# Will this change to a Trainium2 kernel pass its check?

The kernel runs 3 model parts in a row (amd135, samvit, qwen05) on the 8 cores of one Trainium2 chip. It is written with Tile and Bass and kept as a source tree under src/, which a build step joins into one file. The check builds it, runs it in the instruction-level simulator with the race detector on, and compares the outputs with a reference. The source before the change passes.

## The change

~~~diff
--- a/src/samvit/plan.py
+++ b/src/samvit/plan.py
@@ -22,6 +22,7 @@
         b("y", (P, D), BF16, HIDDEN, "q.out"),
         *(b(f"yall{i}", (P, CORES - 1, hi - lo), BF16, qkv, "q.out") for i, (lo, hi) in enumerate(column_groups(D))),
         b("mixed", (P, D), BF16, attn, merge),
+        *(b(f"dbg{i}", (P, 8), BF16, qkv, "q.out") for i in range(5)),
         b("mixT", (P, CHUNKS, P), BF16, merge),
         b("ast", (P, 64), F32, attn),
         b("qT", (P, CHUNKS, P), BF16, qkv, attn),
--- a/src/samvit/qkv.py
+++ b/src/samvit/qkv.py
@@ -9,16 +9,23 @@
     a = env.arena
     col = lambda n: lambda c: env.columns["s"].col(n, c)
     kT, v = (a["s.kT0"], a["s.kT1"]), (a["s.v0"], a["s.v1"])
+    def mark(i, src):
+        talk.send(f"m{i}", lambda r: [(0, a[f"s.dbg{i}"][:8], src)] if r == 1 else [])
+        talk.arrive_at_root([(f"m{i}", 2, [a[f"s.dbg{i}"][:]])])
+    mark(0, xb[:8, 760:768])
     hT, _ = norm.ln_features(env, "s.n1", xb, col("g_a"), col("b_a"), EPS, (6, 7))
     beside()
     env.residual.restart(xb[:])
     env.residual.settle()
     give()
+    mark(1, hT[:8, 5, :8])
     ps = {n: _project(env, n, hT, bank) for n, bank in (("k", 0), ("v", 2))}
     _biased(env, "k", ps["k"], a["s.k.sb"])
+    mark(2, a["s.k.sb"][:8, 760:768])
     transpose_plain(env, "s.psT_k", 6, a["s.k.sb"], kT[0][:], CHUNKS, "act")
     talk.send("k", lambda r: [(r ^ 1, kT[1][:], kT[0][:])], WHOLE)
     _biased(env, "v", ps["v"], v[0])
+    mark(3, v[0][:8, 760:768])
     talk.send("v", lambda r: [(r ^ 1, v[1][:], v[0][:])], WHOLE)
     ready(env, ACT.Exp)
     ps["q"] = _project(env, "q", hT, 4)
--- a/src/schedule.py
+++ b/src/schedule.py
@@ -100,8 +100,8 @@
         return amd_ffn.run(env, l, talk, out, window["hidden"], lambda: extras(env, "hidden"))
 def sam_and_qwen(env, sam, qwen, left):
     a = env.arena
-    names = ("s.kT1", "s.v1", "s.other.hT", "s.back", "a.yall", "s.yall0", "s.yall1", "e.rows", "e.res", "e.parts", "q.all", "q.parts", "q.rows2")
-    sends = ("k", "v", "hT", "y", "y0", "rows", "res", "eparts", "y1.0", "y1.1", "all", "parts", "rows2")
+    names = ("s.kT1", "s.v1", "s.other.hT", "s.back", "a.yall", *(f"s.dbg{i}" for i in range(5)), "s.yall0", "s.yall1", "e.rows", "e.res", "e.parts", "q.all", "q.parts", "q.rows2")
+    sends = (*(f"m{i}" for i in range(5)), "k", "v", "hT", "y", "y0", "rows", "res", "eparts", "y1.0", "y1.1", "all", "parts", "rows2")
     with env.exchange.open([a[n] for n in names], sends) as talk:
         y0 = lambda: handover.rows_to_root(talk, "y0", a["a.y"][:], a["a.yall"])
         sam_qkv.run(env, talk, a["a.y"], left, y0, lambda: env.columns["q"].turn(3))
~~~

## Review

The diff adds five dbg tiles, sends m0 to m4 and a helper mark in src/samvit/qkv.py that is called for indexes 0 to 3 in the hunks shown. Starting from that hunk, what surrounds the mark calls in qkv.py, and how are talk.send, talk.arrive_at_root and the tiles kT0, v0 and xb used there before the change?

~~~text
$ cat -n src/samvit/qkv.py | sed -n '1,60p'
1	from src.common import norm
2	from src.common.activate import ready
3	from src.common.env import ACT, ALU, F32, P
4	from src.common.matmul import project
5	from src.common.routes import WHOLE
6	from src.common.transpose import transpose_plain
7	from src.samvit.config import CHUNKS, D, EPS
8	def run(env, talk, xb, beside, give, meanwhile):
9	    a = env.arena
10	    col = lambda n: lambda c: env.columns["s"].col(n, c)
11	    kT, v = (a["s.kT0"], a["s.kT1"]), (a["s.v0"], a["s.v1"])
12	    hT, _ = norm.ln_features(env, "s.n1", xb, col("g_a"), col("b_a"), EPS, (6, 7))
13	    beside()
14	    env.residual.restart(xb[:])
15	    env.residual.settle()
16	    give()
17	    ps = {n: _project(env, n, hT, bank) for n, bank in (("k", 0), ("v", 2))}
18	    _biased(env, "k", ps["k"], a["s.k.sb"])
19	    transpose_plain(env, "s.psT_k", 6, a["s.k.sb"], kT[0][:], CHUNKS, "act")
20	    talk.send("k", lambda r: [(r ^ 1, kT[1][:], kT[0][:])], WHOLE)
21	    _biased(env, "v", ps["v"], v[0])
22	    talk.send("v", lambda r: [(r ^ 1, v[1][:], v[0][:])], WHOLE)
23	    ready(env, ACT.Exp)
24	    ps["q"] = _project(env, "q", hT, 4)
25	    _biased(env, "q", ps["q"], a["s.q.sb"])
26	    transpose_plain(env, "s.psT_q", 7, a["s.q.sb"], a["s.qT"][:], CHUNKS, "act")
27	    meanwhile()
28	    talk.wait("k", WHOLE, [kT[1][:]])
29	    talk.wait("v", WHOLE, [v[1][:]])
30	def _project(env, n, hT, bank):
31	    ps = env.arena.banks(f"s.ps_{n}", bank, [P, D], F32)
32	    project(env, ps, hT, [env.stream.get(f"s.w_{n}")])
33	    env.stream.free(f"s.w_{n}")
34	    return ps
35	def _biased(env, n, ps, out):
36	    env.dve.tensor_tensor(out=out[:], in0=ps[:], in1=env.arena[f"s.b_{n}"][:], op=ALU.add)
~~~

Lines 8 to 29 of src/samvit/qkv.py show send and wait but no arrive_at_root before the change; xb is read by residual.restart and hT feeds the projections. The diff calls mark for 0 to 3, while m4 and dbg4 are also listed. From talk.send and arrive_at_root in the diff: where are they and exchange.open defined, and who else uses arrive_at_root?

~~~text
$ grep -rnE 'arrive_at_root|def send|def open|exchange\.open|class Exchange|class Talk|def wait|Exchange\(|Arena\(' src
src/qwen05/output.py:5:def send(env, talk):
src/qwen05/output.py:17:    talk.arrive_at_root([("rows2", CORES * abs(BESIDE), [rows[:]])], last=True)
src/schedule.py:41:    env.arena = a = Arena(sbuf, psum, bufs, STAGES, LIMIT)
src/schedule.py:43:    env.exchange = Exchange(env)
src/schedule.py:92:    with env.exchange.open(targets, (*(("n", "nst") if l else ()), "k", "v", "q", "mix0", "mix1", "hT", "st", "y")) as talk:
src/schedule.py:105:    with env.exchange.open([a[n] for n in names], sends) as talk:
src/schedule.py:126:        talk.arrive_at_root([handover.rows_at_root(a["a.yall"], "y0")])
src/schedule.py:137:        talk.arrive_at_root([handover.rows_at_root(a[f"s.yall{i}"], f"y1.{i}") for i in range(2)])
src/common/flow.py:14:    def wait(self, engine, *marks):
src/common/stream.py:46:    def open(self, loads, gate=None, thin=False):
src/common/exchange.py:19:class Talk:
src/common/exchange.py:25:    def send(self, name, moves, width=PAIR, last=False):
src/common/exchange.py:34:    def arrive_at_root(self, waits, last=False):
src/common/exchange.py:52:    def wait(self, name, n, acquire):
src/common/exchange.py:54:class Exchange:
src/common/exchange.py:58:    def open(self, outs, names):
~~~

The grep points to src/common/exchange.py lines 19 to 58 for Talk.send, Talk.arrive_at_root, Talk.wait and Exchange.open, and to src/schedule.py lines 126 and 137 and src/qwen05/output.py line 17 for the other calls of arrive_at_root. How do send and arrive_at_root count, on which core do they wait, and what do they do with semaphores and tile acquisition?

~~~text
$ cat -n src/common/exchange.py | sed -n '1,80p'
1	from contextlib import contextmanager
2	from concourse import bass
3	from src.common.env import CORES
4	from src.common.routes import PAIR, arms, engines
5	GROUP = [list(range(CORES))]
6	PORT = 4
7	TARGETS = 4
8	def transfers(rank, to, lanes, dst, src, end):
9	    out, rows = [], src.shape[0] // len(lanes)
10	    assert rows % PORT == 0, (src.shape, lanes)
11	    for i, e in enumerate(lanes):
12	        pieces = []
13	        for k in range(rows // PORT):
14	            first = rows * i + PORT * ((k + rank + to) % (rows // PORT))
15	            group = slice(first, first + PORT)
16	            pieces.append(([bass.Src(src[group])], [end(dst[group])]))
17	        out.append(bass.RemoteDMATransfer(dma_engine_mask=1 << e, pieces=pieces))
18	    return out
19	class Talk:
20	    def __init__(self, env, cc, names):
21	        self.env, self.cc = env, cc
22	        self.arrive = dict(zip(names, cc.sems))
23	        self.local, self.spread = cc.sems[len(names) :]
24	        self.sent = []
25	    def send(self, name, moves, width=PAIR, last=False):
26	        self.sent.append((moves, abs(width)))
27	        for rank, places in arms(self.env):
28	            sem = name(rank) if callable(name) else name
29	            out = [self._transfers(sem, rank, to, places[to], width, dst, src) for to, dst, src in moves(rank)]
30	            for k in range(0, len(out), TARGETS):
31	                self.cc.remote_dma_fused([t for ts in out[k : k + TARGETS] for t in ts], local_sem=self.local)
32	            if last:
33	                self._wait_for_reads(rank)
34	    def arrive_at_root(self, waits, last=False):
35	        for rank, _ in arms(self.env):
36	            if last:
37	                self._wait_for_reads(rank)
38	            for name, count, acquire in waits if rank == 0 else []:
39	                self.wait(name, count, acquire)
40	    def _wait_for_reads(self, rank):
41	        done = [(width, src) for moves, width in self.sent for _, _, src in moves(rank)]
42	        if done:
43	            self.cc.wait_inc(self.local, sum(w for w, _ in done), acquire_for_writing=[s for _, s in done], block_collective=True)
44	    def _transfers(self, name, rank, to, at, width, dst, src):
45	        end = lambda ap: bass.Dst(ap, rid=at.rid, pnc=at.pnc, write_sem=self.arrive[name].sem)
46	        return transfers(rank, to, engines(rank, to, width), dst, src, end)
47	    def gather(self, name, dst, src, pattern):
48	        cc = self.cc
49	        n = cc.remote_dma_broadcast_einops(dst, src, remote_sem=self.arrive[name], repeat=pattern, local_sem=self.spread)
50	        cc.wait_inc(self.spread, self.env.pool.remote_dma_broadcast_local_sem_inc, acquire_for_writing=[src], block_collective=True)
51	        self.wait(name, n, [dst])
52	    def wait(self, name, n, acquire):
53	        self.cc.wait_inc(self.arrive[name], n, acquire=acquire)
54	class Exchange:
55	    def __init__(self, env):
56	        self.env = env
57	    @contextmanager
58	    def open(self, outs, names):
59	        args = dict(replica_groups=GROUP, sems=len(names) + 2, shared_outs=[o[:] for o in outs], alternate_barrier_sems=True)
60	        with self.env.tc.collective(**args) as cc:
61	            yield Talk(self.env, cc, names)
~~~

Lines 25 to 46 show send issuing, in the arm of each rank, fused DMAs for the moves of that rank with one shared local semaphore, and reads waited for through a last flag (lines 32 and 37); root waits come from line 39 on arrive. Hazards: sources xb, hT, s.k.sb, s.v0 overwritten early; dbg tiles sharing bytes; root waits blocking. Following the plan.py hunk: where do s.k.sb and its neighbours live?

~~~text
$ cat -n src/samvit/plan.py | sed -n '1,60p'
1	from src.common import columns
2	from src.common.arena import Buf
3	from src.common.env import BF16, CORES, F32, P
4	from src.common.matmul import column_groups
5	from src.samvit.config import CHUNKS, D, FH, HEADS
6	STAGES = ["s.qkv", "s.attn", "s.merge", "s.ffn"]
7	LOADED, TURNED = "a0.attn", "a1.qkv"
8	HIDDEN, DOWN = "q.attn", "q.merge"
9	def buffers():
10	    b = lambda n, shape, dtype, first, last=None: Buf("s." + n, shape, dtype, first, last or first)
11	    qkv, attn, merge, ffn = STAGES
12	    return [
13	        *columns.buffers("s", LOADED, TURNED, ffn),
14	        *columns.buffers("eb", "a0.qkv", TURNED, ffn),
15	        *_early(),
16	        b("b_rows", (1, 5 * D + FH), BF16, LOADED, "a0.ffn"),
17	        *(b(f"b_{n}", (P, D), BF16, "a0.ffn", last) for n, last in (("q", qkv), ("k", qkv), ("v", qkv), ("o", merge), ("down", ffn))),
18	        b("b_up", (P, FH), BF16, "a0.ffn", HIDDEN),
19	        b("table", (32, HEADS, 480), BF16, "setup", "a0.qkv"),
20	        b("flips", (32, 4, 32), BF16, "a0.qkv"),
21	        b("bias", (P, HEADS, 2, P), BF16, "a0.qkv", attn),
22	        b("y", (P, D), BF16, HIDDEN, "q.out"),
23	        *(b(f"yall{i}", (P, CORES - 1, hi - lo), BF16, qkv, "q.out") for i, (lo, hi) in enumerate(column_groups(D))),
24	        b("mixed", (P, D), BF16, attn, merge),
25	        b("mixT", (P, CHUNKS, P), BF16, merge),
26	        b("ast", (P, 64), F32, attn),
27	        b("qT", (P, CHUNKS, P), BF16, qkv, attn),
28	        *(b(f"{n}.sb", (P, D), BF16, qkv) for n in "qk"),
29	        *(b(f"kT{i}", (P, CHUNKS, P), BF16, qkv, ("q.out", attn)[i]) for i in range(2)),
30	        *(b(f"v{i}", (P, D), BF16, qkv, ("q.out", attn)[i]) for i in range(2)),
31	        *(b(f"low{i}", (P, 2, 256), F32, attn) for i in range(3)),
32	        *(b(f"probs{i}", (P, 2, 256), BF16, attn) for i in range(2)),
33	        *(b(f"pT{i}", (P, 4, P), BF16, attn) for i in range(2)),
34	        *(x for n, s in (("n1", qkv), ("n2", ffn)) for x in (b(n + ".xn", (P, D), BF16, s), b(n + ".hT", (P, CHUNKS, P), BF16, s, "q.out" if n == "n2" else s), b(n + ".stats", (P, 16), F32, s))),
35	        b("other.hT", (P, CHUNKS, P), BF16, qkv, HIDDEN),
36	        *(b(f"hid{i}T", (P, FH // P, P), BF16, ffn, DOWN) for i in range(2)),
37	        *(b(f"pre{i}", (P, 512), F32, ffn, HIDDEN) for i in range(2)),
38	        *(b(f"hid{i}", (P, 512), BF16, ffn, HIDDEN) for i in range(3)),
39	        b("there", (P, D), F32, HIDDEN, "q.out"),
40	        b("back", (P, D), F32, qkv, DOWN),
41	    ]
42	def _early():
43	    b = lambda n, shape, dtype, first="s.ffn", last="q.in": Buf("e." + n, shape, dtype, first, last)
44	    return [
45	        b("h", (P, CHUNKS, 16), BF16, last="q.out"),
46	        b("rows", (P, CHUNKS, 16), BF16, "s.qkv"),
47	        b("xs", (P, CORES, CHUNKS, 2), F32, last="q.out"),
48	        b("res", (P, CHUNKS, 2), F32, "s.qkv"),
49	        b("pre", (P, 3, 16), F32),
50	        b("hid", (P, 3, 16), BF16),
51	        b("part", (P, CORES, CHUNKS, 2), F32, last="q.out"),
52	        b("parts", (P, CORES, CHUNKS, 2), F32, "s.qkv"),
53	        b("y", (P, CHUNKS, 2), BF16, "q.in"),
54	    ]
~~~

Lines 25 to 46 of src/common/exchange.py show that a sent source is waited for through line 43 with a last flag. Following the schedule.py hunk with names, sends and sam_qkv.run: in which order do the sends and the arrivals at lines 126 and 137 of this window stand?

~~~text
$ cat -n src/schedule.py | sed -n '84,143p'
84	        env.columns["s"].turn(5)
85	        env.columns["e"].turn(5)
86	        warm(env, 6, 4)
87	    elif stage == "attention":
88	        qwen_setup.inputs(env)
89	def amd_layer(env, l, window, out, extras):
90	    partner = ("n1T", "nst1") if l else ()
91	    targets = [env.arena[f"a{l}.{n}"] for n in (*partner, "v", "qT", "kT", "mixed0", "mixed1", "h1T", "fst1", "back")]
92	    with env.exchange.open(targets, (*(("n", "nst") if l else ()), "k", "v", "q", "mix0", "mix1", "hT", "st", "y")) as talk:
93	        values = amd_qkv.run(env, l, talk, lambda: extras(env, "sends"))
94	        extras(env, "arrivals")
95	        env.stream.hold(values[:, 0, :])
96	        env.stream.open(window["attention"])
97	        extras(env, "attention")
98	        amd_attention.run(env, l, talk)
99	        amd_merge.run(env, l, window["merge"])
100	        return amd_ffn.run(env, l, talk, out, window["hidden"], lambda: extras(env, "hidden"))
101	def sam_and_qwen(env, sam, qwen, left):
102	    a = env.arena
103	    names = ("s.kT1", "s.v1", "s.other.hT", "s.back", "a.yall", "s.yall0", "s.yall1", "e.rows", "e.res", "e.parts", "q.all", "q.parts", "q.rows2")
104	    sends = ("k", "v", "hT", "y", "y0", "rows", "res", "eparts", "y1.0", "y1.1", "all", "parts", "rows2")
105	    with env.exchange.open([a[n] for n in names], sends) as talk:
106	        y0 = lambda: handover.rows_to_root(talk, "y0", a["a.y"][:], a["a.yall"])
107	        sam_qkv.run(env, talk, a["a.y"], left, y0, lambda: env.columns["q"].turn(3))
108	        env.stream.hold(a["s.v1"][:, :P])
109	        env.stream.open(sam["attention"])
110	        sam_merge.add_bias(env)
111	        sam_attention.run(env)
112	        sam_merge.run(env)
113	        ffn, early = Ffn(env, talk), Early(env, talk)
114	        early.pick_residual()
115	        warm(env, 3, 3)
116	        ffn.norm()
117	        early.give_rows(a["s.n2.hT"][:])
118	        ffn.share()
119	        early.give_residual()
120	        env.stream.open(sam["early"], thin=True)
121	        ffn.do("P0 A0 P1")
122	        early.up()
123	        ffn.do("F0 A1")
124	        early.down()
125	        ffn.do("P2 F1 A2 P3 F2 A3 P4")
126	        talk.arrive_at_root([handover.rows_at_root(a["a.yall"], "y0")])
127	        early.arrive(qwen_inputs.residual(env))
128	        fill = lambda slot: ffn.do(FILL.get(slot, ""))
129	        first = qwen_qkv.run(env, fill)
130	        env.stream.open(qwen["input"], first)
131	        qwen_attention.run(env, fill)
132	        qwen_merge.run(env, talk, fill)
133	        env.stream.hold(a["q.all"][:, 0, :].bitcast(BF16))
134	        handover.store(env, a["a.y"][:], a["a.yall"], env.outs[0])
135	        qwen_ffn.run(env)
136	        qwen_output.send(env, talk)
137	        talk.arrive_at_root([handover.rows_at_root(a[f"s.yall{i}"], f"y1.{i}") for i in range(2)])
138	        for i, (lo, hi) in enumerate(column_groups(SAM_D)):
139	            handover.store(env, a["s.y"][:, lo:hi], a[f"s.yall{i}"], env.outs[1][:, lo:hi])
140	        qwen_output.run(env, talk)
~~~

Lines 29, 30 and 34 of src/samvit/plan.py keep sent kT0, v0 and n2.hT until q.out, but lines 34 and 28 end n1.hT and s.k.sb at s.qkv, although the diff sends both. Line 126 of src/schedule.py comes well after the marks. Following src/common/exchange.py lines 32, 37 and the Arena of schedule.py line 41: which calls set last, and where do Arena, PAIR, WHOLE, engines and arms stand?

~~~text
$ grep -rnE 'last=True|class Arena|class Buf|PAIR|WHOLE|BESIDE|def engines|def arms|LIMIT' src
src/main.py:3:ALL, PAIRS, PAIR = ("core_a", "core_b", "hbm"), ("core_a", "core_b"), "hbm"
src/main.py:5:    spec = {f"amd135_{n}": (PAIRS, None) for n in ("x", "cos", "sin")}
src/main.py:6:    spec |= {f"amd135_w_{n}": (None, None, PAIR) for n in "qkv"}
src/main.py:7:    spec |= {"amd135_w_gate": (None, None, PAIR), "amd135_w_up": (None, None, PAIR), "amd135_w_down": (None, PAIR, None)}
src/main.py:8:    spec |= {"samvit_w_up": (None, PAIR), "samvit_b_up": (PAIR,), "samvit_w_down": (PAIR, None)}
src/qwen05/output.py:2:from src.common.routes import ASIDE, BESIDE
src/qwen05/output.py:13:    talk.send("rows2", lambda r: [(0, rows[:, r], mine[:])], BESIDE)
src/qwen05/output.py:17:    talk.arrive_at_root([("rows2", CORES * abs(BESIDE), [rows[:]])], last=True)
src/samvit/early.py:2:from src.common.routes import PAIR, cores
src/samvit/early.py:30:        self.talk.wait(name, PAIR, [dst[:]])
src/samvit/early.py:58:        self.talk.wait("eparts", CORES * PAIR, [self.parts[:]])
src/samvit/attention.py:7:PAIRS = HEADS // 2
src/samvit/attention.py:11:        super().__init__(env, PAIRS, TURNS)
src/samvit/attention.py:51:            m = accumulate(self.env, self.o[:, h, :], [(pT[:, 2 * i + b, :], self.v[b][:, h * E : (h + 1) * E]) for b in range(2)], last=True)
src/samvit/attention.py:58:        for p in range(PAIRS):
src/samvit/attention.py:65:        self.go("mix", PAIRS - 1)
src/samvit/qkv.py:5:from src.common.routes import WHOLE
src/samvit/qkv.py:20:    talk.send("k", lambda r: [(r ^ 1, kT[1][:], kT[0][:])], WHOLE)
src/samvit/qkv.py:22:    talk.send("v", lambda r: [(r ^ 1, v[1][:], v[0][:])], WHOLE)
src/samvit/qkv.py:28:    talk.wait("k", WHOLE, [kT[1][:]])
src/samvit/qkv.py:29:    talk.wait("v", WHOLE, [v[1][:]])
src/schedule.py:34:LIMIT = 206 * 1024
src/schedule.py:41:    env.arena = a = Arena(sbuf, psum, bufs, STAGES, LIMIT)
src/schedule.py:42:    env.stream = Stream(env, a.top, LIMIT - a.top)
src/common/handover.py:2:from src.common.routes import PAIR
src/common/handover.py:6:    return name, (CORES - 1) * PAIR, [gathered[:]]
src/common/arena.py:9:class Buf:
src/common/arena.py:38:class Arena:
src/common/routes.py:5:PAIR, WHOLE = 2, 16
src/common/routes.py:6:BESIDE, ASIDE = -4, -2
src/common/routes.py:13:def engines(me, to, width):
src/common/routes.py:15:    if width == PAIR:
src/common/routes.py:17:    if width == BESIDE:
src/common/routes.py:21:    assert width == WHOLE and me // 4 == to // 4
src/common/routes.py:23:def arms(env):
src/common/ffn.py:3:from src.common.routes import WHOLE
src/common/ffn.py:6:    talk.send(name, lambda r: [(r ^ 1, theirs, mine)], WHOLE, last=last)
src/common/ffn.py:7:    talk.wait(name, WHOLE, [theirs])
src/common/exchange.py:4:from src.common.routes import PAIR, arms, engines
src/common/exchange.py:25:    def send(self, name, moves, width=PAIR, last=False):
(47 lines in all)
~~~

PAIR is 2 in src/common/routes.py line 5, equal to the count in mark. Line 17 of src/qwen05/output.py sets last in the closing arrival; common/ffn.py line 6 passes one through. Schedule.py lines 41 and 42 give Stream what lies above a.top. How does the Arena of src/common/arena.py place tiles, release them at the end of their last stage, and order a successor after a DMA reading the source?

~~~text
$ cat -n src/common/arena.py | sed -n '1,80p'
1	from dataclasses import dataclass
2	from src.common.env import BANK, BF16
3	ALIGN, BURST = 32, 256
4	SMALL = 1536
5	def aligned(n, size):
6	    a = BURST if size >= BURST else ALIGN
7	    return -(-n // a) * a
8	@dataclass(frozen=True)
9	class Buf:
10	    name: str
11	    shape: tuple
12	    dtype: object
13	    first: str
14	    last: str
15	    @property
16	    def bytes(self):
17	        n = 2 if self.dtype == BF16 else 4
18	        for d in self.shape[1:]:
19	            n *= d
20	        return aligned(n, n)
21	def place(bufs, stages):
22	    at = {s: i for i, s in enumerate(stages)}
23	    end = lambda b: at[b.last] + (b.bytes <= SMALL)
24	    done, offsets = [], {}
25	    for b in sorted(bufs, key=lambda b: -b.bytes):
26	        lo, hi = at[b.first], end(b)
27	        assert lo <= hi, b
28	        alive = sorted((offsets[o.name], o.bytes) for o in done if at[o.first] <= hi and lo <= end(o))
29	        start = 0
30	        for o, size in alive:
31	            if start + b.bytes <= o:
32	                break
33	            start = max(start, aligned(o + size, b.bytes))
34	        assert b.name not in offsets, b.name
35	        offsets[b.name] = start
36	        done.append(b)
37	    return offsets, aligned(max(offsets[b.name] + b.bytes for b in bufs), BURST)
38	class Arena:
39	    def __init__(self, sbuf, psum, bufs, stages, limit):
40	        self.sbuf, self.psum = sbuf, psum
41	        self.bufs = {b.name: b for b in bufs}
42	        self.offsets, self.top = place(bufs, stages)
43	        self.limit = limit
44	        self.tiles = {}
45	        self.count = 0
46	    def __getitem__(self, name):
47	        if name not in self.tiles:
48	            b = self.bufs[name]
49	            self.tiles[name] = self.sbuf.tile(list(b.shape), b.dtype, name=name.replace(".", "_"), offset=self.offsets[name])
50	        return self.tiles[name]
51	    def at(self, name, shape, dtype, offset):
52	        assert offset >= self.top, (name, offset, self.top)
53	        return self.sbuf.tile(list(shape), dtype, name=name.replace(".", "_"), offset=offset)
54	    def banks(self, name, first, shape, dtype):
55	        self.count += 1
56	        return self.psum.tile(list(shape), dtype, name=f"{name.replace('.', '_')}_{self.count}", offset=first * BANK)
~~~

Lines 22 to 37 of src/common/arena.py place by stages; lines 4 and 23 add a stage for tiles up to 1536 bytes; nothing there orders a successor after a DMA. Tiles n1.hT and s.k.sb may therefore be overlaid from s.merge on. Following remote_dma_fused and acquire_for_writing in exchange.py lines 31 and 43: what does the library say about a sent source before its wait?

~~~text
$ grep -rnE 'acquire_for_writing|def remote_dma_fused|def collective|shared_outs|class .*Collective|local_sem\b.*(read|src|wait)' lib/concourse
(library or docs, not printed)
~~~

The grep in lib/concourse points to open_sends.py lines 2 and 654, on sends whose local semaphore is still open, and to tile.py lines 603 to 644, where the ordering of sources is said to need an explicit wait. The root waits, the placement and the open sources remain. At open_sends.py from line 1: which writers into a sent source are rejected?

~~~text
$ cat -n lib/concourse/open_sends.py | sed -n '1,60p'
(library or docs, not printed)
~~~

Lines 1 to 6 of open_sends.py concern resets of descriptor rings while sends are open, not overwrites of a source, so it does not show the rule for writers; whether the added sends cause a reset is open. The earlier grep points to tile.py lines 603 to 644. What do those lines order for a source between its send and its later wait, and for unused shared outputs?

~~~text
$ cat -n lib/concourse/tile.py | sed -n '603,682p'
(library or docs, not printed)
~~~

Lines 632 to 645 of tile.py say that Tile does not follow the completion of a send counted on local_sem, and that the kernel has to announce it by a wait naming the sources; they do not settle unused outputs. In this window that wait is the closing one, after stages that may overlay n1.hT and s.k.sb. What do the docs say of an overlapping tile when an older tile is still used later, and of the size of the semaphore ring?

~~~text
$ grep -rnE '[Rr]elease.*(overlap|slot|last|tile)|overlap.*(tile|offset|wait)|[Dd]eadlock|offset=|ring of|collective sem|max.*sems' docs
(library or docs, not printed)
~~~

Lines 48 and 246 of docs/trainium-docs/programming-models/02-tile.md say that a tile placed with offset= waits, at its first write, for earlier-written tiles that it overlaps, and that the release of a tile depends on its accessors; the ring size did not appear and stays open. Line 43 of src/common/exchange.py is a late accessor of n1.hT and s.k.sb. In lines 44 to 66 of 02-tile.md, for which users of the older tile does an overlapping write wait?

~~~text
$ cat -n docs/trainium-docs/programming-models/02-tile.md | sed -n '44,66p'
(library or docs, not printed)
~~~

Line 48 of 02-tile.md answers for the last use: the first write of a tile placed with offset= waits for that of each tile written earlier on bytes it shares. The closing wait of exchange.py line 43 names n1.hT and s.k.sb on rank 1, while the plan frees their bytes earlier. Exact overlay offsets, the semaphore ring size and descriptor resets stay open. Does the check end in a deadlock?

## Verdict

1. The change adds dbg0 to dbg4, semaphores m0 to m4 and four sends from rank 1 to rank 0, whose sources are xb, hT, s.k.sb and v0.
2. Counts: PAIR is 2 (routes.py line 5) and mark waits for 2. exchange.py lines 26 and 41 to 43 add each width to the closing local wait. This matches, if engines gives two lanes, which was not read.
3. Root waits: in the order printed, rank 1 waits for nothing from rank 0 between its marks (qkv.py lines 28 and 29 follow them), so these waits show no cycle.
4. Sources: before, plan.py lines 29, 30 and 34 kept kT0, v0 and n2.hT until q.out. n1.hT and s.k.sb end at s.qkv; at 1536 bytes, if CHUNKS is 6 and D 768, arena.py lines 4 and 23 add only s.attn. Later tiles, such as mixT or those of s.ffn, likely take their bytes; the offsets were not computed.
5. Send reads are tracked by local_sem, and the wait naming the sources is exchange.py line 43, reached with last, as in output.py line 17. It is a use of n1.hT and s.k.sb. Per 02-tile.md line 48 an overlaying tile's first write waits for that last use, while the closing wait stands behind work that needs the overlaying tile. That is a cycle, and weighs most.
6. Still open: semaphore ring size, descriptor resets, exact placement of dbg tiles. They weigh less.

Forecast: deadlock.

## The check

~~~text
tile_stack_amd135_samvit_qwen05.py: 51 modules, 1991 lines
E   concourse.bass_interp.DeadlockException: Deadlock detected!
E   Tile e_xs_7569 (needed by I-7774, InstTensorTensor from src/samvit/early.py:26) is waiting for a slot of tag 'offset=73216 bytes=384 bufs=1 align_bytes=32' of pool 'arena' (bufs=1); live tiles on the bytes of that tag's free slots: s_k_sb_6956.
E   If tiles on the same bytes must be live at the same time, give one of them other bytes, for example with offset= or a larger ring window.
Core 0 deadlocked waiting for tile slot e_xs_7569 (space=SB, bytes=49152, tag=Some("offset=73216 bytes=384 bufs=1 align_bytes=32_arena_95")) in I-7774
(cores stuck: [0]; every core's waits and its program are in check.log)
1 failed
~~~

## Finding the cause

The check ended in a deadlock: e_xs at offset 73216 waits for s_k_sb, whose closing wait is a later use. n1.hT, also sent, ends at s.qkv in plan.py line 35. A cure could prolong both tiles, if the arena and the stream have room. From Stream(env, a.top, LIMIT - a.top) in schedule.py line 42: where do the stream and arena lines that use this size stand?

~~~text
$ grep -rnE 'a\.top|arena\.top|LIMIT|class Stream|self\.size|self\.room|self\.base|self\.ring|STAGES|k\.sb|n1\.hT' src
src/qwen05/plan.py:7:STAGES = ["q.in", "q.qkv", "q.attn", "q.merge", "q.ffn", "q.out"]
src/samvit/plan.py:6:STAGES = ["s.qkv", "s.attn", "s.merge", "s.ffn"]
src/samvit/plan.py:11:    qkv, attn, merge, ffn = STAGES
src/samvit/qkv.py:23:    _biased(env, "k", ps["k"], a["s.k.sb"])
src/samvit/qkv.py:24:    mark(2, a["s.k.sb"][:8, 760:768])
src/samvit/qkv.py:25:    transpose_plain(env, "s.psT_k", 6, a["s.k.sb"], kT[0][:], CHUNKS, "act")
src/schedule.py:33:STAGES = ["setup", *amd_plan.STAGES, *sam_plan.STAGES, *qwen_plan.STAGES]
src/schedule.py:34:LIMIT = 206 * 1024
src/schedule.py:39:    bufs = [Buf("x", (P, D), F32, "setup", "q.merge"), *consts.buffers(STAGES[-1]), *root.buffers("setup", STAGES[-1])]
src/schedule.py:41:    env.arena = a = Arena(sbuf, psum, bufs, STAGES, LIMIT)
src/schedule.py:42:    env.stream = Stream(env, a.top, LIMIT - a.top)
src/common/stream.py:24:class Stream:
src/common/stream.py:26:        self.env, self.base, self.size = env, base, size
src/common/stream.py:38:            if head + n <= self.size:
src/common/stream.py:53:                tile = self.env.arena.at(load.name, load.shape, BF16, self.base + start)
src/amd135/plan.py:5:STAGES = [f"a{l}.{s}" for l in range(LAYERS) for s in ("qkv", "attn", "merge", "ffn")]
~~~

The check's message names e_xs and s_k_sb, and src/schedule.py line 42 gives the weight stream the space above a.top. The place of the stream was named by the grep for def open at src/common/stream.py line 46. How does the stream use its start and size, and what happens if a higher top leaves it less room?

~~~text
$ cat -n src/common/stream.py | sed -n '1,80p'
1	from collections import deque
2	from dataclasses import dataclass
3	from src.common.arena import aligned
4	from src.common.env import BF16, P
5	from src.common.order import after
6	from src.common.routes import cores
7	DEPTH = 8
8	LANDED = 16
9	@dataclass(frozen=True)
10	class Load:
11	    name: str
12	    shape: tuple
13	    source: object
14	    home: str = None
15	    queues: tuple = ("sp",)
16	    @property
17	    def bytes(self):
18	        n = 2
19	        for d in self.shape[1:]:
20	            n *= d
21	        return aligned(n, n)
22	def matrix(name, w):
23	    return Load(name, (P, w.shape[0] // P, w.shape[1]), w.rearrange("(c p) n -> p c n", p=P))
24	class Stream:
25	    def __init__(self, env, base, size):
26	        self.env, self.base, self.size = env, base, size
27	        self.sems = [env.tc.alloc_semaphore(f"load{i}") for i in range(DEPTH)]
28	        self.held = deque()
29	        self.released = set()
30	        self.tiles = {}
31	        self.head = self.count = 0
32	        self.thin = None
33	    def _fits(self, n):
34	        if not self.held:
35	            return 0
36	        tail, head = self.held[0][1], self.head
37	        if head > tail:
38	            if head + n <= self.size:
39	                return head
40	            return 0 if n <= tail else None
41	        return head if head + n <= tail else None
42	    def hold(self, arrival):
43	        row = self.env.arena["c.row"]
44	        n = arrival.shape[-1]
45	        self.env.sp.dma_start(out=row[:, :n], in_=arrival[0:1])
46	    def open(self, loads, gate=None, thin=False):
47	        for load in loads:
48	            if load.home:
49	                tile = self.env.arena[load.home]
50	            else:
51	                start = self._fits(load.bytes)
52	                assert start is not None, f"no ring bytes for {load.name}: {[h[0] for h in self.held]}"
53	                tile = self.env.arena.at(load.name, load.shape, BF16, self.base + start)
54	                self.head = start + load.bytes
55	                self.held.append((load.name, start, self.head))
56	            (self._start_thin if thin else self._start)(load, tile, gate)
57	            self.tiles[load.name] = tile
58	    def _start(self, load, tile, gate):
59	        env, sem = self.env, self.sems[self.count % DEPTH]
60	        self.count += 1
61	        queues, by_rank = [{"sp": env.sp, "act": env.act}[q] for q in load.queues], callable(load.source)
62	        pieces = load.source(0) if by_rank else load.source if isinstance(load.source, list) else [(slice(None), load.source)]
63	        with env.tc.tile_critical(name=f"load{self.count}", done={(sem, LANDED * len(pieces)): [tile[:]]}):
64	            if gate is not None:
65	                after(env, env.tc.active_crit_inst, gate, "the stream is closed until here")
66	            for some in map(load.source, cores(env, list(dict.fromkeys(queues)))) if by_rank else [pieces]:
67	                for i, (part, source) in enumerate(some):
68	                    queues[i % len(queues)].dma_start(out=tile[part], in_=source).then_inc(sem, LANDED)
69	    def _start_thin(self, load, tile, _):
70	        n, sp = load.shape[1], self.env.sp
71	        pieces = load.source if isinstance(load.source, list) else [(slice(None), load.source)]
72	        step = LANDED * len(pieces)
73	        self.thin = self.thin or [self.env.tc.alloc_semaphore(f"thin{i}") for i in range(2)]
74	        with self.env.tc.tile_critical(name=f"thin_{load.name}", done={(self.thin[i], step * len(range(i, n, 2))): [tile[:]] for i in range(2)}):
75	            for c in range(n):
76	                if c > 1:
77	                    sp.wait_ge(self.thin[c % 2], step * (c // 2))
78	                for part, source in pieces:
79	                    sp.dma_start(out=tile[part, c : c + 1], in_=source[:, c : c + 1]).then_inc(self.thin[c % 2], LANDED)
80	    def get(self, name):
~~~

Stream lines 33 to 55 assert that a weight fits in the size left above a.top, so growth of the arena could raise "no ring bytes". The grep for a.top lists s.k.sb at qkv.py lines 23 to 25. From the message's e_xs, s_k_sb and arena: what else does check.log print about tiles waiting, live tiles, offsets, and the closing wait?

~~~text
$ grep -rnE 's_k_sb|s_n1_hT|e_xs|waiting for a slot|live tiles' check.log
11020:Core 0 deadlocked waiting for tile slot e_xs_7569 (space=SB, bytes=49152, tag=Some("offset=73216 bytes=384 bufs=1 align_bytes=32_arena_95")) in instruction I-7774
19600:I-7776:  PL RemoteDMAHostgenTriggerAnt deps=[I-7774,I-94] no_sync_deps=[I-7772,I-6719] wait:S[monotonic_255]>=R[Pool_monotonic_255_cnt] out=[sym_ap(e_res_6714), sym_ap(e_res_6714), sym_ap(e_res_6714), sym_ap(e_res_6714), sym_ap(e_res_6714), sym_ap(e_res_6714), sym_ap(e_res_6714), sym_ap(e_res_6714), sym_ap(e_res_
19601:I-7777:  PL RemoteDMAHostgenTriggerAnt deps=[I-7774,I-94] no_sync_deps=[I-7776] out=[sym_ap(e_res_6714), sym_ap(e_res_6714), sym_ap(e_res_6714), sym_ap(e_res_6714), sym_ap(e_res_6714), sym_ap(e_res_6714), sym_ap(e_res_6714), sym_ap(e_res_6714), sym_ap(e_res_6714), sym_ap(e_res_6714), sym_ap(e_res_6714), sym_ap(e_
19608:I-7778:  PL RemoteDMAHostgenTriggerAnt deps=[I-7774,I-94] no_sync_deps=[I-7772,I-6719] wait:S[monotonic_255]>=R[Pool_monotonic_255_cnt] out=[sym_ap(e_res_6714), sym_ap(e_res_6714), sym_ap(e_res_6714), sym_ap(e_res_6714), sym_ap(e_res_6714), sym_ap(e_res_6714), sym_ap(e_res_6714), sym_ap(e_res_6714), sym_ap(e_res_
19609:I-7779:  PL RemoteDMAHostgenTriggerAnt deps=[I-7774,I-94] no_sync_deps=[I-7778] out=[sym_ap(e_res_6714), sym_ap(e_res_6714), sym_ap(e_res_6714), sym_ap(e_res_6714), sym_ap(e_res_6714), sym_ap(e_res_6714), sym_ap(e_res_6714), sym_ap(e_res_6714), sym_ap(e_res_6714), sym_ap(e_res_6714), sym_ap(e_res_6714), sym_ap(e_
19620:I-7780:  PL RemoteDMAHostgenTriggerAnt deps=[I-7774,I-94] no_sync_deps=[I-7772,I-6719] wait:S[monotonic_255]>=R[Pool_monotonic_255_cnt] out=[sym_ap(e_res_6714), sym_ap(e_res_6714), sym_ap(e_res_6714), sym_ap(e_res_6714), sym_ap(e_res_6714), sym_ap(e_res_6714), sym_ap(e_res_6714), sym_ap(e_res_6714), sym_ap(e_res_
19621:I-7781:  PL RemoteDMAHostgenTriggerAnt deps=[I-7774,I-94] no_sync_deps=[I-7780] out=[sym_ap(e_res_6714), sym_ap(e_res_6714), sym_ap(e_res_6714), sym_ap(e_res_6714), sym_ap(e_res_6714), sym_ap(e_res_6714), sym_ap(e_res_6714), sym_ap(e_res_6714), sym_ap(e_res_6714), sym_ap(e_res_6714), sym_ap(e_res_6714), sym_ap(e_
19628:I-7782:  PL RemoteDMAHostgenTriggerAnt deps=[I-7774,I-94] no_sync_deps=[I-7772,I-6719] wait:S[monotonic_255]>=R[Pool_monotonic_255_cnt] out=[sym_ap(e_res_6714), sym_ap(e_res_6714), sym_ap(e_res_6714), sym_ap(e_res_6714), sym_ap(e_res_6714), sym_ap(e_res_6714), sym_ap(e_res_6714), sym_ap(e_res_6714), sym_ap(e_res_
19629:I-7783:  PL RemoteDMAHostgenTriggerAnt deps=[I-7774,I-94] no_sync_deps=[I-7782] out=[sym_ap(e_res_6714), sym_ap(e_res_6714), sym_ap(e_res_6714), sym_ap(e_res_6714), sym_ap(e_res_6714), sym_ap(e_res_6714), sym_ap(e_res_6714), sym_ap(e_res_6714), sym_ap(e_res_6714), sym_ap(e_res_6714), sym_ap(e_res_6714), sym_ap(e_
[cut]
~~~

Log line 11020 repeats the wait of e_xs in I-7774, and between lines 19600 and 19629 stand RemoteDMA triggers on PL that depend on I-7774; the lines printed do not show the closing wait. Prolonging k.sb and n1.hT should cure it if xb, which is a.y, already lives long enough. From schedule.py line 107: how long does the plan keep a.y and the tiles of later stages?

~~~text
$ grep -rnE 'b\("y|b\("yall|"q\.out"|b\(.*"s\.(attn|merge|ffn)"' src
src/qwen05/plan.py:7:STAGES = ["q.in", "q.qkv", "q.attn", "q.merge", "q.ffn", "q.out"]
src/qwen05/plan.py:11:        *columns.buffers("q", LOADED, "s.qkv", "q.out"),
src/qwen05/plan.py:20:        b("st", (P, 64), F32, "q.in", "q.out"),
src/qwen05/plan.py:37:        b("row", (P, HALF_ROW + ROW), F32, "q.in", "q.out"),
src/qwen05/plan.py:38:        b("all", (P, CORES, HALF_ROW), F32, "s.qkv", "q.out"),
src/qwen05/plan.py:41:        b("part", (P, CORES, CHUNKS, MINE), F32, "q.ffn", "q.out"),
src/qwen05/plan.py:42:        b("parts", (P, CORES, CHUNKS, MINE), F32, "s.qkv", "q.out"),
src/qwen05/plan.py:43:        b("total", (P, CHUNKS, MINE), F32, "q.out"),
src/qwen05/plan.py:44:        b("mine2", (P, CHUNKS, MINE), BF16, "q.out"),
src/qwen05/plan.py:45:        b("rows2", (P, CORES, CHUNKS, MINE), BF16, LOADED, "q.out"),
src/qwen05/plan.py:46:        b("yT", (P, CHUNKS, SEQS), BF16, "q.out"),
src/qwen05/plan.py:47:        b("y", (SEQS, CHUNKS, P), BF16, "q.out"),
src/samvit/plan.py:22:        b("y", (P, D), BF16, HIDDEN, "q.out"),
src/samvit/plan.py:23:        *(b(f"yall{i}", (P, CORES - 1, hi - lo), BF16, qkv, "q.out") for i, (lo, hi) in enumerate(column_groups(D))),
src/samvit/plan.py:25:        *(b(f"dbg{i}", (P, 8), BF16, qkv, "q.out") for i in range(5)),
src/samvit/plan.py:30:        *(b(f"kT{i}", (P, CHUNKS, P), BF16, qkv, ("q.out", attn)[i]) for i in range(2)),
src/samvit/plan.py:31:        *(b(f"v{i}", (P, D), BF16, qkv, ("q.out", attn)[i]) for i in range(2)),
src/samvit/plan.py:35:        *(x for n, s in (("n1", qkv), ("n2", ffn)) for x in (b(n + ".xn", (P, D), BF16, s), b(n + ".hT", (P, CHUNKS, P), BF16, s, "q.out" if n == "n2" else s), b(n + ".stats", (P, 16), F32, s))),
src/samvit/plan.py:40:        b("there", (P, D), F32, HIDDEN, "q.out"),
src/samvit/plan.py:46:        b("h", (P, CHUNKS, 16), BF16, last="q.out"),
src/samvit/plan.py:48:        b("xs", (P, CORES, CHUNKS, 2), F32, last="q.out"),
src/samvit/plan.py:52:        b("part", (P, CORES, CHUNKS, 2), F32, last="q.out"),
src/samvit/plan.py:54:        b("y", (P, CHUNKS, 2), BF16, "q.in"),
src/amd135/plan.py:15:        Buf("a.y", (P, D), BF16, "a1.ffn", "q.out"),
src/amd135/plan.py:16:        Buf("a.yall", (P, CORES - 1, D), BF16, "s.qkv", "q.out"),
~~~

The message blames s_k_sb alone, and the diff also sends hT, the tile that norm.ln_features in src/common/norm.py is likely to name after its prefix s.n1. Before the plan line for n1.hT is changed: which arena name does ln_features give to the tile that it returns as hT?

~~~text
$ cat -n src/common/norm.py | sed -n '1,60p'
1	from src.common.env import ACT, ALU
2	from src.common.matmul import column_groups
3	from src.common.root import inverse_root
4	from src.common.transpose import transpose_affine
5	def rms_features(env, name, xb, hT, gain, banks):
6	    return transpose_affine(env, name, banks, xb, hT, gain, None, xb.shape[1] // 128)
7	def rms_squares(env, xb, junk, stats):
8	    for i, (lo, hi) in enumerate(column_groups(xb.shape[1])):
9	        env.act.activation(junk[:, lo:hi], xb[:, lo:hi], ACT.Square, scale=xb.shape[1] ** -0.5, accum_out=stats[:, 2 + i : 3 + i])
10	def rms_scale(env, stats, eps):
11	    env.dve.tensor_tensor(out=stats[:, 0:1], in0=stats[:, 2:3], in1=stats[:, 3:4], op=ALU.add)
12	    inverse_root(env, stats[:, 1:2], stats[:, 0:1], eps)
13	    return stats[:, 1:2]
14	def ln_features(env, pre, x, gain, bias, eps, banks):
15	    a = env.arena
16	    xn, hT, st = a[f"{pre}.xn"], a[f"{pre}.hT"], a[f"{pre}.stats"]
17	    d = x.shape[1]
18	    half = d // 2
19	    first, _ = (env.dve.bn_stats(out=st[:, 2 + 6 * i : 8 + 6 * i], in_=x[:, i * half : (i + 1) * half]) for i in range(2))
20	    env.dve.bn_aggr(out=st[:, 0:2], in_=st[:, 2:14])
21	    inverse_root(env, st[:, 14:15], st[:, 1:2], eps)
22	    env.dve.scalar_tensor_tensor(out=st[:, 15:16], in0=st[:, 0:1], scalar=-1.0, in1=st[:, 14:15], op0=ALU.mult, op1=ALU.mult)
23	    env.dve.tensor_scalar(out=xn[:, :half], in0=x[:, :half], scalar1=st[:, 0:1], scalar2=st[:, 14:15], op0=ALU.subtract, op1=ALU.mult)
24	    env.act.activation(xn[:, half:], x[:, half:], ACT.Identity, scale=st[:, 14:15], bias=st[:, 15:16])
25	    transpose_affine(env, f"{pre}.psT", banks, xn, hT, gain, bias, d // 128)
26	    return hT, first
~~~

A cure by longer tile lives depends on room, since src/schedule.py line 42 gives the stream the bytes between a.top and LIMIT. The later stages belong to src/qwen05/plan.py, named by the grep for STAGES. Which tiles live in the Qwen stages there, and how large are they?

~~~text
$ cat -n src/qwen05/plan.py | sed -n '1,50p'
1	from src.common import columns
2	from src.common.arena import Buf
3	from src.common.env import BF16, CORES, F32, P
4	from src.qwen05.config import BLOCKS, CHUNKS, E, FC, G, HALF_ROW, KV, MINE, PAST, ROW, SEQS
5	LOADED, CACHED = "a1.qkv", "s.qkv"
6	KEYS = ("a1.attn", "a1.ffn")
7	STAGES = ["q.in", "q.qkv", "q.attn", "q.merge", "q.ffn", "q.out"]
8	def buffers():
9	    b = lambda n, shape, dtype, first, last=None: Buf("q." + n, shape, dtype, first, last or first)
10	    return [
11	        *columns.buffers("q", LOADED, "s.qkv", "q.out"),
12	        b("kraw", (P, MINE, KV, BLOCKS * E), BF16, *KEYS),
13	        b("v", (P, MINE, KV, BLOCKS * E), BF16, CACHED, "q.attn"),
14	        b("kT", (P, MINE, PAST), BF16, KEYS[1], "q.attn"),
15	        b("pick", (P, SEQS), F32, LOADED, "q.in"),
16	        b("turn", (P, P), BF16, LOADED, "q.qkv"),
17	        b("mine", (P, MINE), F32, LOADED, "q.attn"),
18	        b("b_v", (MINE, P), BF16, LOADED, "q.qkv"),
19	        b("sq", (P, CHUNKS, MINE), F32, "q.in", "q.merge"),
20	        b("st", (P, 64), F32, "q.in", "q.out"),
21	        b("hT", (P, CHUNKS, MINE), BF16, "q.in", "q.qkv"),
22	        b("qk", (P, G + 1, MINE), F32, "q.qkv"),
23	        b("qkb", (P, G + 1, MINE), BF16, "q.qkv"),
24	        b("qkt", (P, G + 1, MINE), F32, "q.qkv"),
25	        b("qT", (P, MINE, 32), BF16, LOADED, "q.attn"),
26	        b("kn", (P, MINE), BF16, "q.qkv", "q.attn"),
27	        b("vn", (MINE, P), BF16, "q.qkv", "q.attn"),
28	        b("probs", (P, PAST), BF16, "q.attn"),
29	        b("places", (P, MINE * G), F32, LOADED, "q.attn"),
30	        b("heads", (P, P), F32, LOADED, "q.attn"),
31	        b("invE", (P, MINE * G), F32, "q.attn"),
32	        b("invF", (P, MINE * G), F32, "q.attn"),
33	        b("pn", (P, MINE), BF16, "q.attn"),
34	        b("pnT", (MINE, P), BF16, "q.attn"),
35	        b("pT", (P, BLOCKS, MINE * KV, G), BF16, "q.attn"),
36	        b("mixT", (P, MINE, G), BF16, "q.attn", "q.merge"),
37	        b("row", (P, HALF_ROW + ROW), F32, "q.in", "q.out"),
38	        b("all", (P, CORES, HALF_ROW), F32, "s.qkv", "q.out"),
39	        b("silu", (P, FC, SEQS), BF16, "q.ffn"),
40	        b("hidT", (P, FC, SEQS), BF16, "q.ffn"),
41	        b("part", (P, CORES, CHUNKS, MINE), F32, "q.ffn", "q.out"),
42	        b("parts", (P, CORES, CHUNKS, MINE), F32, "s.qkv", "q.out"),
43	        b("total", (P, CHUNKS, MINE), F32, "q.out"),
44	        b("mine2", (P, CHUNKS, MINE), BF16, "q.out"),
45	        b("rows2", (P, CORES, CHUNKS, MINE), BF16, LOADED, "q.out"),
46	        b("yT", (P, CHUNKS, SEQS), BF16, "q.out"),
47	        b("y", (SEQS, CHUNKS, P), BF16, "q.out"),
48	    ]
~~~

Norm.py line 16 shows that ln_features returns the tile s.n1.hT, and amd135/plan.py line 15 keeps a.y until q.out, so xb needs no edit. Sizes in qwen05/plan.py do not show the arena top, so room stays open. Does the check pass once s.k.sb and s.n1.hT also live until q.out, like the other sent tiles?

The scheduler says that e_xs, written by the instruction from early.py line 26, waits for its bytes at offset 73216, which s_k_sb still holds. The change makes s.k.sb and s.n1.hT sources of sends in src/samvit/qkv.py (mark 2 and mark 1). Each sent source is named again by the closing wait in src/common/exchange.py line 43, reached from qwen05/output.py line 17. The plan ends both tiles at s.qkv, so place in arena.py, which adds one stage at most, gave the bytes of s.k.sb to e_xs from s.ffn on. The write of e_xs waits for the last use of s.k.sb, the closing wait, which stands behind later work that needs e_xs. The sources kT0, v0 and a.y live until q.out. The marks were added without the same for these two.

~~~diff
--- a/src/samvit/plan.py
+++ b/src/samvit/plan.py
@@ -26,13 +26,13 @@
         b("mixT", (P, CHUNKS, P), BF16, merge),
         b("ast", (P, 64), F32, attn),
         b("qT", (P, CHUNKS, P), BF16, qkv, attn),
-        *(b(f"{n}.sb", (P, D), BF16, qkv) for n in "qk"),
+        *(b(f"{n}.sb", (P, D), BF16, qkv, "q.out" if n == "k" else qkv) for n in "qk"),
         *(b(f"kT{i}", (P, CHUNKS, P), BF16, qkv, ("q.out", attn)[i]) for i in range(2)),
         *(b(f"v{i}", (P, D), BF16, qkv, ("q.out", attn)[i]) for i in range(2)),
         *(b(f"low{i}", (P, 2, 256), F32, attn) for i in range(3)),
         *(b(f"probs{i}", (P, 2, 256), BF16, attn) for i in range(2)),
         *(b(f"pT{i}", (P, 4, P), BF16, attn) for i in range(2)),
-        *(x for n, s in (("n1", qkv), ("n2", ffn)) for x in (b(n + ".xn", (P, D), BF16, s), b(n + ".hT", (P, CHUNKS, P), BF16, s, "q.out" if n == "n2" else s), b(n + ".stats", (P, 16), F32, s))),
+        *(x for n, s in (("n1", qkv), ("n2", ffn)) for x in (b(n + ".xn", (P, D), BF16, s), b(n + ".hT", (P, CHUNKS, P), BF16, s, "q.out"), b(n + ".stats", (P, 16), F32, s))),
         b("other.hT", (P, CHUNKS, P), BF16, qkv, HIDDEN),
         *(b(f"hid{i}T", (P, FH // P, P), BF16, ffn, DOWN) for i in range(2)),
         *(b(f"pre{i}", (P, 512), F32, ffn, HIDDEN) for i in range(2)),
~~~

The build likely passes the tile slot wait, because no later tile shares bytes with s.k.sb or s.n1.hT before the closing wait. The check likely passes on 8 cores. The main doubts are a larger arena that leaves the weight stream too few bytes, and the size of the semaphore ring.

~~~text
tile_stack_amd135_samvit_qwen05.py: 51 modules, 1991 lines
Relative error of output 0 in the simulator: 6.340e-03
Relative error of output 1 in the simulator: 7.968e-03
Relative error of output 2 in the simulator: 8.570e-03
1 passed
~~~

The fix was run again with one part left out at a time (lines of the changed kernel):
- src/samvit/plan.py:29: needed; without it: E   concourse.bass_interp.DeadlockException: Deadlock detected!
- src/samvit/plan.py:35: not needed, the check passes without it.

What is left of the fix, which passes:

~~~diff
--- a/src/samvit/plan.py
+++ b/src/samvit/plan.py
@@ -26,7 +26,7 @@
         b("mixT", (P, CHUNKS, P), BF16, merge),
         b("ast", (P, 64), F32, attn),
         b("qT", (P, CHUNKS, P), BF16, qkv, attn),
-        *(b(f"{n}.sb", (P, D), BF16, qkv) for n in "qk"),
+        *(b(f"{n}.sb", (P, D), BF16, qkv, "q.out" if n == "k" else qkv) for n in "qk"),
         *(b(f"kT{i}", (P, CHUNKS, P), BF16, qkv, ("q.out", attn)[i]) for i in range(2)),
         *(b(f"v{i}", (P, D), BF16, qkv, ("q.out", attn)[i]) for i in range(2)),
         *(b(f"low{i}", (P, 2, 256), F32, attn) for i in range(3)),
~~~

## Why

In src/samvit/qkv.py, mark(2) makes s.k.sb the source of a send from rank 1, so the closing wait (src/common/exchange.py line 43, reached from src/schedule.py line 140) names it again, while src/samvit/plan.py ended it at s.qkv. The build deadlocked: e_xs, written by src/samvit/early.py line 26 (called at src/schedule.py line 119, before that wait), needed bytes where s_k_sb was live. Keeping s.k.sb until q.out let the check pass; with that part left out, a deadlock returned. The runs do not isolate the closing wait as what kept s_k_sb live, nor show why s.n1.hT held without a longer life.

In these runs, s.k.sb as a sent source failed with a planned life ending at s.qkv and held with one until q.out, while s.n1.hT, also sent, held with the short one.

Read before the verdict: src/samvit/qkv.py:1-60, src/common/exchange.py:1-80, src/samvit/plan.py:1-60, src/schedule.py:84-143, src/common/arena.py:1-80, lib/concourse/open_sends.py:1-60, lib/concourse/tile.py:603-682, docs/trainium-docs/programming-models/02-tile.md:44-66.
